# Will this change to a Trainium2 kernel pass its check?

The kernel runs 4 model parts in a row (falcon, t5enc, olmo, t5dec) on the 8 cores of one Trainium2 chip. It is written with Tile and Bass and kept as a source tree under src/, which a build step joins into one file. The check builds it, runs it in the instruction-level simulator with the race detector on, and compares the outputs with a reference. The source before the change passes.

## The change

~~~diff
--- a/src/common/handover.py
+++ b/src/common/handover.py
@@ -9,8 +9,8 @@
     ex.broadcast(name, x, src, BY_SENDER, group)
 def tokens_to_all(ex, name, x, src, group=None):
     ex.broadcast(name, x, src, SPREAD, group)
-def own_tokens(ex, name, own, src):
-    ex.exchange(name, own, src, TOKENS)
+def own_tokens(ex, name, own, src, group=None):
+    ex.exchange(name, own, src, TOKENS, group)
 def own_columns(engine, out, x, pid):
     engine.tensor_copy(out, x[:, bass.ds(pid * CW, CW)])
 def on_rank0(tc, engine, emit):
--- a/src/olmo/stages.py
+++ b/src/olmo/stages.py
@@ -22,10 +22,10 @@
     first_loads(s)
     make_constants(s)
     s.const.make("identf", "causal", "onesf")
-def load_ahead(s, keys_values):
+def load_ahead(s, keys):
     s.stream.load([half_load(s, 4), half_load(s, 5)], gate=[s.prog.next_x.behind])
-    keys_values()
-    s.wo_load = wo_load(s)
+    keys()
+    s.stream.load([wo_load(s)])
     ffn_tiles(s)
 def start(s):
     s.x, s.xown = s.prog.next_x.rows, s.prog.next_x.own
@@ -85,7 +85,7 @@
     act, dve = s.nc.scalar.copy, s.nc.vector.tensor_copy
     fill("squares")
     qk_scales(s)
-    load_ffn(s, [s.wo_load, *s.gu_loads[:2]], s.ssq_all[:])
+    load_ffn(s, s.gu_loads[:2], s.ssq_all[:])
     kh = [scale_keys(s, i, s.kr[i]) for i in range(NT)]
     qh = [scale_queries(s, i, s.qr[i]) for i in range(NT)]
     open_scores(s, 0)
@@ -122,20 +122,23 @@
     send_mix(s, 1, mt)
     s.ex.settle("rows")
     make_late_constants(s)
-def output_projection(s, fill):
+def output_projection(s, fill, values, stores):
     s.ys = []
     x_part(s, 0)
     fill("mixed")
     for i in range(NT):
         s.ys.append(o_project(s, i))
-        s.ex.broadcast(f"y{i}", s.y_all[i][:], s.ys[i][:], BY_SENDER, group="sends")
-    s.ex.arrive("y0")
-    load_ffn(s, s.gu_loads[2:], s.y_all[0][:])
+        s.ex.exchange(f"y{i}", s.y_all[i][:], s.ys[i][:], BY_SENDER, group="sends")
+    load_ffn(s, s.gu_loads[2:6], s.y_all[0][:])
+    values()
+    s.stream.load(s.gu_loads[6:8])
+    stores()
+    s.stream.load(s.gu_loads[8:])
     for one in s.down_loads:
         s.stream.load([one])
     s.plan.leave(0)
     fill("rows")
-def hidden(s, share):
+def hidden(s):
     act, dve = s.nc.scalar.copy, s.nc.vector.tensor_copy
     y_norm(s, 0)
     for q, evac in enumerate((act, act, dve, dve)):
@@ -144,11 +147,9 @@
     gate_up_open(s, early)
     gate_up(s, early, range(0, 2), slice(0, P))
     x_part(s, 1)
-    s.ex.arrive("y1", hold=True)
     y_norm(s, 1)
     for q, evac in enumerate((act, act, dve, dve)):
         y_part(s, 1, q, evac)
-    share()
     gate_up(s, early, range(0, 2), slice(P, T))
     gate_up_open(s, late)
     gate_up(s, late, range(0, 2))
--- a/src/schedule.py
+++ b/src/schedule.py
@@ -13,13 +13,12 @@
     ("t5enc", t5enc.hidden, ("olmo", olmo.load_half), ("t5dec", t5dec.load_source)),
     ("olmo", olmo.early),
     ("t5enc", t5enc.rows),
-    ("olmo", olmo.load_ahead, ("t5dec", t5dec.load_keys_values)),
-    ("t5enc", t5enc.last_stores),
+    ("olmo", olmo.load_ahead, ("t5dec", t5dec.load_keys)),
     ("olmo", olmo.queries_keys_values),
     ("olmo", olmo.attention, ("t5dec", t5dec.fill)),
-    ("olmo", olmo.output_projection, ("t5dec", t5dec.fill)),
+    ("olmo", olmo.output_projection, ("t5dec", t5dec.fill), ("t5dec", t5dec.load_values), ("t5enc", t5enc.last_stores)),
     ("t5dec", t5dec.early),
-    ("olmo", olmo.hidden, ("t5dec", t5dec.share)),
+    ("olmo", olmo.hidden),
     ("t5dec", t5dec.early_rest),
     ("olmo", olmo.down_and_rows, ("t5dec", t5dec.fill)),
     ("t5dec", t5dec.load_behind_x),
--- a/src/t5dec/config.py
+++ b/src/t5dec/config.py
@@ -20,15 +20,15 @@
 UNITS_OLMO = dict(
     squares="T0.5.7 T1.4.6 T2.5.7 T3.4.6",
     mixed="K0.6",
-    rows="K1.4 V0.5 V1.4",
-    last="A0 K2.3 V2.0",
+    rows="K1.4 K2.5 K3.4",
+    last="A0 V0.3 V1.0",
 )
-UNITS_A = "K3"
-UNITS_B = "V3 X0 K4 G0 K5"
-UNITS_C = ("V4", "K6 K7 V5")
+UNITS_A = "V2"
+UNITS_B = "V3 X0 G0 *4"
+UNITS_C = ("K4", "K5 K6 K7 V4 V5")
 UNITS_X = ("v6 w6", "v7 w7", "", "")
 WARM_K, WARM_V = 1, 2
 WARM_MIX2, WARM_U2 = 13, 7
 DESC_BUSY, DESC_FREE = 1024, 8192
-DOWN_FIRST, DOWN_REST = (4,), (0, 1, 2, 3, 5, 6, 7)
+DOWN_AHEAD, DOWN_BEHIND = (0, 1, 2), (3, 4, 5, 6, 7)
 
--- a/src/t5dec/plan.py
+++ b/src/t5dec/plan.py
@@ -1,13 +1,13 @@
 from src.common.arena import Plan
 from src.common.config import CW, D, KB, KD, P
 from src.common.stream import by_rows, one_row
-from src.t5dec.config import DOWN_FIRST, DOWN_REST, FL, RT
+from src.t5dec.config import DOWN_AHEAD, FL, RT
 SBUF = {
     **{f"{name}{n}": 76 + 4 * n for n in range(4) for name in ("mem", "memT")},
     **{f"memT{n}": 4 * n - 16 for n in range(4, RT)},
     "wck": 56, "wcv": 64, "kT": 72, "v": 176,
     "wv": 152, "wq": 160, "wk": 168, "wo": 195, "wcq": 180, "g_a_row": 16, "g_c_row": 203, "g_m_row": 203.5,
-    "x_squares": 52, "mix1_all": 136, "u1_all": 140, "u2_all": 144, "mix2_all": 188, "outg": 132, "hid_all": 56,
+    "x_squares": 52, "mix1_all": 136, "u1_all": 140, "u2_all": 144, "mix2_all": 188, "outg": 176, "hid_all": 56,
     "wco": 92, "wg0": 100, "wu0": 105, "wg1": 110, "wu1": 115,
     "wg2": 160, "wu2": 165, "wg3": 170, "wu3": 152,
     **{f"wd{n}": at for n, at in enumerate((20, 22.5, 25, 27.5, 120, 157, 0, 2.5))},
@@ -34,9 +34,9 @@
 def first_loads(st):
     return row(st, "g_a", D) + row(st, "g_c", CW) + row(st, "g_m", CW)
 def next_loads(st):
-    return square(st, "wco") + ffn(st, 0) + ffn(st, 1) + w_down(st, DOWN_FIRST)
+    return square(st, "wo") + square(st, "wcq") + square(st, "wco") + ffn(st, 0)
 def last_loads(st):
-    return ffn(st, 2) + ffn(st, 3) + w_down(st, DOWN_REST)
+    return ffn(st, 1) + ffn(st, 2) + ffn(st, 3) + w_down(st, DOWN_AHEAD)
 def ffn(st, n):
     slots = lambda src: by_rows(st.ins[src])[:, 4 * n : 4 * n + 4, :]
     return [st.filled(f"{name}{n}", [P, 4, FL], slots(src)) for name, src in (("wg", "w_gate"), ("wu", "w_up"))]
--- a/src/t5dec/project.py
+++ b/src/t5dec/project.py
@@ -37,6 +37,6 @@
     for m in range(2):
         ps = st.bank("x2n", [P, P], n=m)
         st.nc.tensor.transpose(ps[:], xT[:, m, :], st.const.identf[:])
-        st.nc.vector.tensor_copy(out=cols[:, m, :], in_=ps[:])
+        st.copied = st.nc.vector.tensor_copy(out=cols[:, m, :], in_=ps[:])
     return xn
 
--- a/src/t5dec/stages.py
+++ b/src/t5dec/stages.py
@@ -5,13 +5,13 @@
 from src.common.pe import accumulate, project_T
 from src.common.program import Layer
 from src.t5dec.config import (
-    DESC_BUSY, DESC_FREE, HALF, KF, RT, S, T, UNITS_A, UNITS_B, UNITS_C, UNITS_OLMO, WARM_K, WARM_MIX2, WARM_U2, WARM_V,
-    half,
+    DESC_BUSY, DESC_FREE, DOWN_BEHIND, HALF, KF, RT, S, T, UNITS_A, UNITS_B, UNITS_C, UNITS_OLMO, WARM_K, WARM_MIX2, WARM_U2,
+    WARM_V, half,
 )
 from src.t5dec.cross import cross_attention
 from src.t5dec.ffn import down_matmuls, ffn_banks, ffn_hidden, ffn_matmuls
 from src.t5dec.memory import OWN_TILES, share_tiles, units
-from src.t5dec.plan import UNIT_BANKS, first_loads, last_loads, mem, next_loads, plan, square
+from src.t5dec.plan import UNIT_BANKS, first_loads, last_loads, mem, next_loads, plan, square, w_down
 from src.t5dec.project import gained_residual, project_residual, residual_by_token, square_row
 from src.t5dec.selfatt import (
     act_copy, broadcast_tokens, dve_scaled, self_mix, self_probT, self_qk, self_scores, self_softmax, self_v,
@@ -27,28 +27,27 @@
         project_T(self.nc, out, weight, x, then=self.ex.forget_all, **how)
 def load_source(st, n):
     st.stream.load(mem(st, n), desc=DESC_BUSY)
-def load_keys_values(st):
+def load_keys(st):
     st.tile("kT", [P, 2, S])
     st.tile("v", [P, RT, CW])
-    st.stream.load(mem(st, OWN_TILES - 1) + square(st, "wck") + square(st, "wcv"), desc=DESC_BUSY)
+    st.stream.load(mem(st, OWN_TILES - 1) + square(st, "wck"))
+def load_values(st):
+    st.stream.load(square(st, "wcv"))
 def fill(st, place):
     units(st, UNITS_OLMO[place])
-def share(st):
-    share_tiles(st, range(OWN_TILES))
 def early(st):
     st.stream.load(first_loads(st) + square(st, "wv"), desc=DESC_FREE)
 def early_rest(st):
     st.stream.load(square(st, "wq") + square(st, "wk"), desc=DESC_FREE)
-    st.stream.load(square(st, "wo") + square(st, "wcq"), desc=DESC_BUSY)
 def load_behind_x(st):
     st.stream.load(next_loads(st), gate=st.prog.next_x.rows, desc=DESC_BUSY)
-def open_block(st):
+def landing_zones(st):
     names = ("mix1_all", "u1_all", "u2_all")
     st.mix1_all, st.u1_all, st.u2_all = (st.tile(name, [P, KD, T]) for name in names)
     st.mix2_all = st.tile("mix2_all", [P, 2, KD, HALF])
     st.rows1, st.rows2 = (st.tile(name, [N_CORES, T], F32) for name in ("rows1", "rows2"))
     st.arriving = [st.mix1_all, st.u1_all, st.rows1, st.mix2_all, st.u2_all, st.rows2]
-    st.ex.open(16, st.arriving)
+    st.ex.land(*st.arriving)
 def flat(t):
     return t[:].rearrange("p k t -> p (k t)")
 def part(t, n):
@@ -69,10 +68,11 @@
     pT, rq = self_v(st, lambda: self_probT(st, prob, sums))
     st.keep_warm(WARM_V, 0)
     mix1 = self_mix(st, pT, rq)
-    open_block(st)
-    st.ex.exchange("mix1", flat(st.mix1_all), flat(mix1), SPREAD, group="mix1")
+    landing_zones(st)
+    st.ex.exchange("self", flat(st.mix1_all), flat(mix1), SPREAD, group="sends")
+    share_tiles(st, range(OWN_TILES))
     units(st, UNITS_B)
-    st.ex.settle("mix1")
+    st.ex.settle("sends")
     def send_u1(m, u):
         if m == 1:
             st.ex.exchange("u1", flat(st.u1_all), flat(u), SPREAD)
@@ -84,6 +84,7 @@
     st.ex.exchange("q1", st.rows1[:], square_row(st, "o", sq1)[:], ROWS)
     st.x1g = gained_residual(st, "x1g", st.x1, g_m)
     units(st, UNITS_C[1])
+    st.ex.settle("shared")
 def cross(st):
     st.stream.load(last_loads(st), gate=[st.u1_all[:]], desc=DESC_FREE)
     cross_attention(st, st.u1_all, st.rows1, lambda a, mix2: st.ex.exchange(
@@ -95,6 +96,7 @@
     x2, sq2 = project_residual(st, "co", "wco", parts, st.x1, st.x1g, st.t["g_m"], send_u2)
     st.ex.exchange("q2", st.rows2[:], square_row(st, "co", sq2)[:], ROWS)
     st.x2n = residual_by_token(st, x2)
+    st.stream.load(w_down(st, DOWN_BEHIND), after=st.copied, desc=DESC_BUSY)
     st.keep_warm(WARM_U2, 3)
 def feed_forward(st):
     st.hid_all = st.tile("hid_all", [P, KF, T])
--- a/src/t5enc/config.py
+++ b/src/t5enc/config.py
@@ -10,7 +10,7 @@
 N_SN, N_PB, N_PT = 2, 4, 8
 N_XY = 3
 N_HID = 4
-N_OUT = 4
+N_SEND = 3
 SSQ_GROUPS = ((0,), (1,), (2, 3), (4, 5))
 N_NEXT = 2
 def input_shard_spec():
--- a/src/t5enc/ffn.py
+++ b/src/t5enc/ffn.py
@@ -4,7 +4,7 @@
 from src.common.handover import columns_to_all, own_tokens, store_rows, to_rank0
 from src.common.norms import times_rows
 from src.common.pe import accumulate, project_T, turns
-from src.t5enc.config import NF, NT, N_NEXT, N_OUT
+from src.t5enc.config import NF, NT, N_NEXT, N_SEND
 from src.t5enc.oproj import ffn_columns, ssq_group
 def gate_up(e, i, j, bank):
     weight = lambda k, half: (e.w_g, e.w_u)[half][k // 8][:, k % 8, block(j)]
@@ -15,7 +15,7 @@
 def gelu(e, g, gu):
     return e.nc.scalar.activation(out=g[:], in_=gu[:, 0:P], func=ACTF.Gelu_apprx_tanh)
 def multiplied(e, i, j, g, gu):
-    return e.nc.vector.tensor_tensor(e.hid[i % 3][:, block(j)], g[:], gu[:, P : 2 * P], ALU.mult)
+    return e.nc.vector.tensor_tensor(e.hid[i % N_SEND][:, block(j)], g[:], gu[:, P : 2 * P], ALU.mult)
 def ffn_up(e, i, j):
     bank = e.next_bank()
     gate_up(e, i, j, bank)
@@ -31,7 +31,7 @@
         ("pe", NF): [*e.w_g, *e.w_u, e.xy[i]],
         ("dve", NF): [*banks, e.rb2[i % 2]],
         ("act", NF): [],
-        ("mul", NF): [*e.gu, *e.gl, e.hid[i % 3]],
+        ("mul", NF): [*e.gu, *e.gl, e.hid[i % N_SEND]],
     }
     if i + 1 < NT:
         done["mul", 3] = [e.ssq[ssq_group(i + 1)], e.sst[(i + 1) % 2]]
@@ -49,7 +49,7 @@
 def send_hid(e, i):
     land = e.hid_all[i] = e.tile(f"hid_all{i}", [P, 8, NF * P])
     e.ex.land(land)
-    e.ex.broadcast(f"hid{i}", land[:], e.hid[i % 3][:], BY_SENDER)
+    e.ex.broadcast(f"hid{i}", land[:], e.hid[i % N_SEND][:], BY_SENDER, group=f"hidden{i % N_SEND}")
     e.nc.gpsimd.nop()
     e.ex.forget(f"hid{i}", e.ex.arrive(f"hid{i}"))
 def down(e, i, lo, hi):
@@ -60,15 +60,15 @@
     forget = lambda inst: e.ex.forget(f"hid{i}", inst)
     accumulate(nc, bank[:, lo:hi], pairs, start=False, then=forget, skip_group_check=True)
     copy = nc.vector.tensor_copy if i == NT - 1 and hi == CW else nc.scalar.copy
-    copy(e.outp[i % N_OUT][:, lo:hi], bank[:, lo:hi])
+    copy(e.outp[i][:, lo:hi], bank[:, lo:hi])
 def send_out(e, i, lo, hi):
-    src = e.outp[i % N_OUT][:, lo:hi]
+    src = e.outp[i][:, lo:hi]
     if lo == 0:
         e.rows[i] = e.tile(f"rows{i}", [P, 8, CW])
         e.ex.land(e.rows[i])
     if i < N_NEXT:
-        columns_to_all(e.ex, f"rows{i}", e.rows[i][:], src)
-        own_tokens(e.ex, f"own{i}", e.own[:, i, :], src)
+        columns_to_all(e.ex, f"rows{i}", e.rows[i][:], src, group="rows")
+        own_tokens(e.ex, f"own{i}", e.own[:, i, :], src, group="rows")
     else:
         piece = (src, lambda rank: e.rows[i][:, rank, lo:hi])
         to_rank0(e.ex, {f"rows{i}": range(8)}, [piece], wait=hi == CW, group="rows")
--- a/src/t5enc/plan.py
+++ b/src/t5enc/plan.py
@@ -3,7 +3,7 @@
 from src.common.config import BF16, CW, D, F32, KB, KD, P, block
 from src.common.stream import Load, by_blocks, by_rows
 from src.t5enc.config import (
-    DH, FC, HEADS, NB, NF, NT, N_HID, N_NEXT, N_OUT, N_PB, N_PT, N_SN, N_XY, SSQ_GROUPS, STRIP, T,
+    DH, FC, HEADS, NB, NF, NT, N_HID, N_NEXT, N_PB, N_PT, N_SEND, N_SN, N_XY, SSQ_GROUPS, STRIP, T,
 )
 SBUF = dict(
     w_g=0,
@@ -35,7 +35,7 @@
     for names, size in (
         (("gu0", "gu1", "gu2"), 4 * P), (("gl0", "gl1", "gl2"), 2 * P), (("rb2_0", "rb2_1"), 4 * P),
         (("hid0", "hid1", "hid2"), 10 * P), (("sst0", "sst1"), 512),
-        ([f"outp{n}" for n in range(N_OUT)], 2 * CW),
+        ([f"outp{n}" for n in range(NT)], 2 * CW),
     ):
         for name in names:
             fixed[name], at = at, at + size
@@ -95,5 +95,5 @@
     e.pb, e.pt = e.tiles("pb", N_PB, [P, T]), e.tiles("pt", N_PT, [P, T])
 def ffn_tiles(e):
     e.gu, e.gl, e.rb2 = e.tiles("gu", 3, [P, 2 * P]), e.tiles("gl", 3, [P, P]), e.tiles("rb2_", 2, [P, P], F32)
-    e.hid, e.outp, e.sst = e.tiles("hid", 3, [P, NF * P]), e.tiles("outp", N_OUT, [P, CW]), e.tiles("sst", 2, [P, 256])
+    e.hid, e.outp, e.sst = e.tiles("hid", N_SEND, [P, NF * P]), e.tiles("outp", NT, [P, CW]), e.tiles("sst", 2, [P, 256])
 
--- a/src/t5enc/stages.py
+++ b/src/t5enc/stages.py
@@ -6,7 +6,7 @@
 from src.common.planner import dve_us
 from src.common.program import Layer
 from src.t5enc.attention import attend, normalize, scores, softmax, transpose_mix, transpose_p
-from src.t5enc.config import DH, NF, NT, N_NEXT, T
+from src.t5enc.config import DH, NF, NT, N_NEXT, N_SEND, T
 from src.t5enc.ffn import down, ffn_unit, ffn_up, send_hid, send_out, store_out
 from src.t5enc.oproj import ffn_columns, ffn_row, ffn_row_on_pool, ffn_stats, project_o, residual_t, send_xy
 from src.t5enc.plan import (
@@ -45,7 +45,7 @@
         own_columns(e.nc.gpsimd, e.xs[:, i, :], e.x[i], e.prog.pid(e.nc.gpsimd))
 def attention(e):
     attention_tiles(e)
-    e.ex.open(49, [*e.mix, *e.xy, *e.ssq, e.own])
+    e.ex.open(67, [*e.mix, *e.xy, *e.ssq, e.own])
     attention_banks(e)
     e.ring = e.banks(RINGS["attention"])
     e.s = [e.bank("s", [P, 1024], n=n) for n in range(2)]
@@ -156,6 +156,8 @@
     def unit(i):
         if i == 1:
             ffn_row(e, i)
+        if i >= N_SEND:
+            e.ex.settle(f"hidden{i % N_SEND}")
         ffn_unit(e, i)
         if i + 1 < NT:
             ffn_stats(e, i + 1)
~~~

## Review

The change touches placement, exchange groups and load order of three layers. Which files does src/ hold?

~~~text
$ wc -l src/*
     1 src/NAME
   206 src/build.py
    49 src/common/arena.py
    16 src/common/attention.py
    15 src/common/config.py
    42 src/common/constants.py
   134 src/common/exchange.py
    24 src/common/gated.py
    41 src/common/handover.py
    33 src/common/norms.py
    27 src/common/order.py
    42 src/common/pe.py
   131 src/common/planner.py
    59 src/common/program.py
    41 src/common/routes.py
    58 src/common/stream.py
   121 src/falcon/attention.py
    20 src/falcon/config.py
    81 src/falcon/down.py
   105 src/falcon/ln1.py
    45 src/falcon/mlp.py
    76 src/falcon/oproj.py
    18 src/falcon/plan.py
   118 src/falcon/qkv.py
    65 src/falcon/stages.py
   127 src/falcon/start.py
    10 src/main.py
    60 src/olmo/attention.py
    19 src/olmo/config.py
    51 src/olmo/ffn.py
    36 src/olmo/final.py
    51 src/olmo/oproj.py
    61 src/olmo/plan.py
    48 src/olmo/qkv.py
    42 src/olmo/spreads.py
   199 src/olmo/stages.py
    37 src/schedule.py
    33 src/t5dec/config.py
   106 src/t5dec/cross.py
    34 src/t5dec/ffn.py
    61 src/t5dec/memory.py
    45 src/t5dec/plan.py
    41 src/t5dec/project.py
   111 src/t5dec/selfatt.py
   136 src/t5dec/stages.py
    41 src/t5enc/attention.py
    21 src/t5enc/config.py
    78 src/t5enc/ffn.py
    63 src/t5enc/oproj.py
    98 src/t5enc/plan.py
    63 src/t5enc/qkv.py
   171 src/t5enc/stages.py
  3411 total
~~~

src/ holds 52 files, with the exchange code in src/common/exchange.py. The change alters groups, removes arrive calls and opens no block in t5dec. How do open and land count?

~~~text
$ cat -n src/common/exchange.py | sed -n '1,80p'
1	from contextlib import ExitStack
2	import concourse.bass as bass
3	from concourse import mybir
4	from src.common.config import CHIP, ENG, N_CORES
5	from src.common.routes import ARMS, address, mask_of, rank_of
6	BY_SENDER = dict(repeat="R p f -> S p R f")
7	ROWS = dict(repeat="R p f -> S (R p) f")
8	SPREAD = dict(repeat="R (i j) f -> S (R i) (j f)", sizes={"i": 16, "j": 8})
9	TOKENS = dict(rearrange="R (S t) c -> S (t R) c")
10	TOKENS_STACKED = dict(rearrange="R (S t) c -> S (R t) c")
11	TOKENS_BY_SENDER = dict(rearrange="R (S t) c -> S t R c")
12	OWN_SENDS = "own sends"
13	class Group:
14	    def __init__(self, slot):
15	        self.slot, self.due, self.sources = slot, dict.fromkeys(range(N_CORES), 0), {r: [] for r in range(N_CORES)}
16	class Exchange:
17	    def __init__(self, tc):
18	        self.tc, self.cc = tc, None
19	    def open(self, slots, landing, alternate=False):
20	        self.close()
21	        self.landing, self.block = [t[:] for t in landing], ExitStack()
22	        self.cc = self.block.enter_context(
23	            self.tc.collective(
24	                replica_groups=CHIP, sems=slots, shared_outs=self.landing, alternate_barrier_sems=alternate
25	            )
26	        )
27	        self.slots, self.owed, self.groups, self.sent = {}, {}, {}, {}
28	    def close(self):
29	        if self.cc is not None:
30	            self.settle_all()
31	            assert len(self.slots) == len(self.cc.sems) and not self.owed, (len(self.slots), list(self.owed))
32	            self.block.close()
33	            self.cc = None
34	    def land(self, *tiles):
35	        self.landing.extend(t[:] for t in tiles)
36	    def slot(self, name):
37	        if name not in self.slots:
38	            assert len(self.slots) < len(self.cc.sems), f"{name}: the block has {len(self.slots)} semaphores"
39	            self.slots[name] = self.cc.sems[len(self.slots)]
40	        return self.slots[name]
41	    def _group(self, name):
42	        if name not in self.groups:
43	            self.groups[name] = Group(self.slot(("settled", name)))
44	        return self.groups[name]
45	    def _owe(self, name, rank, count, aps):
46	        counts, zones = self.owed.setdefault(name, (dict.fromkeys(range(N_CORES), 0), []))
47	        counts[rank] += count
48	        zones.extend(ap for ap in aps if not any(ap is one for one in zones))
49	    def broadcast(self, name, dst, src, pattern, group=None):
50	        one = group and self._group(group)
51	        count = self.cc.remote_dma_broadcast_einops(
52	            dst, src, remote_sem=self.slot(name), local_sem=one.slot if one else None, **pattern
53	        )
54	        trigger = self.cc.last_trigger.ins
55	        self.sent.setdefault(name, []).append(trigger)
56	        self.tc.add_to_no_dep_group(OWN_SENDS, trigger)
57	        for rank in range(N_CORES):
58	            self._owe(name, rank, count, [dst])
59	            if one:
60	                one.due[rank] += self.tc.nc.gpsimd.remote_dma_broadcast_local_sem_inc
61	                one.sources[rank].append(src)
62	    def send(self, plan, group=None, then=None, engines=(ENG.Pool,), forget=False):
63	        one, seen = group and self._group(group), set()
64	        steps = {rank: plan(rank) for rank in range(N_CORES)}
65	        for rank, sends in steps.items():
66	            for name, moves in sends:
67	                self.slot(name)
68	                for lanes, _, dsts in moves:
69	                    for to, dst in dsts:
70	                        self._owe(name, to, len(lanes), [dst])
71	        for arm in self.tc.SwitchCoreId(list(engines), n=ARMS):
72	            rank = rank_of(arm)
73	            for name, moves in steps[rank]:
74	                transfers, taken = [], 0
75	                for lanes, src, dsts in moves:
76	                    mask = mask_of(lanes)
77	                    assert not mask & taken, (name, rank, lanes)
78	                    taken |= mask
79	                    to = []
80	                    for core, dst in dsts:
~~~

What do the remaining lines 81 to 134 define for waits and settling?

~~~text
$ cat -n src/common/exchange.py | sed -n '81,134p'
81	                        rid, pnc = address(arm, core, mask)
82	                        to.append(bass.Dst(dst, rid=rid, pnc=pnc, write_sem=self.slot(name).sem))
83	                    transfers.append(bass.RemoteDMATransfer(dma_engine_mask=mask, srcs=[src], dsts=to))
84	                    if one and rank not in seen:
85	                        one.sources[rank].append(src)
86	                sent = self.cc.remote_dma_fused(transfers, local_sem=one.slot if one else None)
87	                if forget:
88	                    self.tc.declare_no_dep(sent.ins, group=OWN_SENDS, reason="no bytes in common with them")
89	                if one and rank not in seen:
90	                    one.due[rank] += taken.bit_count()
91	            seen.add(rank)
92	            if then:
93	                then(rank)
94	    def arrive(self, name, aps=None, hold=False):
95	        counts, zones = self.owed.pop(name)
96	        assert len(set(counts.values())) == 1, (name, counts)
97	        return self.cc.wait_inc(
98	            self.slot(name), counts[0], acquire=zones if aps is None else aps, block_collective=hold
99	        )
100	    def arrive_at(self, rank, name, aps):
101	        return self.cc.wait_inc(self.slot(name), self.owed[name][0][rank], acquire=aps)
102	    def forget_owed(self, names):
103	        for name in names:
104	            self.owed.pop(name, None)
105	    def exchange(self, name, dst, src, pattern, group=None):
106	        self.broadcast(name, dst, src, pattern, group)
107	        return self.arrive(name)
108	    def settle(self, name):
109	        group = self.groups[name]
110	        due, group.due = group.due, dict.fromkeys(range(N_CORES), 0)
111	        sources, group.sources = group.sources, {r: [] for r in range(N_CORES)}
112	        if len(set(due.values())) == 1:
113	            every = []
114	            for ap in (ap for r in range(N_CORES) for ap in sources[r]):
115	                if not any(ap is one for one in every):
116	                    every.append(ap)
117	            self._settled(group, due[0], every)
118	        elif any(due.values()):
119	            for arm in self.tc.SwitchCoreId([ENG.Pool], n=ARMS):
120	                self._settled(group, due[rank_of(arm)], sources[rank_of(arm)])
121	    def _settled(self, group, count, sources):
122	        if count:
123	            self.cc.wait_inc(group.slot, count, acquire_for_writing=sources, block_collective=True)
124	    def settle_all(self):
125	        for name in self.groups:
126	            self.settle(name)
127	    def forget(self, name, inst):
128	        for trigger in self.sent[name]:
129	            every = mybir.DependencyQuery.ANY_SYNC
130	            self.tc.declare_no_dep(inst.ins, trigger, query=every, reason="the arrivals cover this core's own block")
131	        return inst
132	    def forget_all(self, inst):
133	        self.tc.declare_no_dep(inst.ins, group=OWN_SENDS, reason="the arrivals cover this core's own block")
134	        return inst
~~~

Lines 36 to 44 give a slot per name and per group, and line 31 asserts at close that the count equals the block size; settling waits hold the collective. In which order does src/schedule.py run the stages, and what follows t5dec?

~~~text
$ cat -n src/schedule.py | sed -n '1,37p'
1	from functools import partial
2	from src.common.program import program
3	from src.falcon import stages as falcon
4	from src.olmo import stages as olmo
5	from src.t5dec import stages as t5dec
6	from src.t5enc import stages as t5enc
7	LAYERS = {"falcon": falcon.Falcon, "t5enc": t5enc.Encoder, "olmo": olmo.Decoder, "t5dec": t5dec.CrossDecoder}
8	STAGES = (
9	    ("falcon", falcon.up_to_hidden),
10	    ("falcon", falcon.down_and_rows, ("t5enc", t5enc.plan_early)),
11	    ("t5enc", t5enc.start),
12	    ("t5enc", t5enc.attention),
13	    ("t5enc", t5enc.hidden, ("olmo", olmo.load_half), ("t5dec", t5dec.load_source)),
14	    ("olmo", olmo.early),
15	    ("t5enc", t5enc.rows),
16	    ("olmo", olmo.load_ahead, ("t5dec", t5dec.load_keys_values)),
17	    ("t5enc", t5enc.last_stores),
18	    ("olmo", olmo.queries_keys_values),
19	    ("olmo", olmo.attention, ("t5dec", t5dec.fill)),
20	    ("olmo", olmo.output_projection, ("t5dec", t5dec.fill)),
21	    ("t5dec", t5dec.early),
22	    ("olmo", olmo.hidden, ("t5dec", t5dec.share)),
23	    ("t5dec", t5dec.early_rest),
24	    ("olmo", olmo.down_and_rows, ("t5dec", t5dec.fill)),
25	    ("t5dec", t5dec.load_behind_x),
26	    ("t5dec", t5dec.self_attention, ("olmo", olmo.last_rows)),
27	    ("t5dec", t5dec.cross),
28	    ("t5dec", t5dec.feed_forward),
29	)
30	def run_layers(tc, ins, outs):
31	    with program(tc, ins, outs) as prog:
32	        layers = {name: layer(prog) for name, layer in LAYERS.items()}
33	        for name, stage, *guests in STAGES:
34	            with tc.nc.named_scope(stage.__name__):
35	                stage(layers[name], *(partial(work, layers[guest]) for guest, work in guests))
36	    for layer in layers.values():
37	        layer.plan.check()
~~~

src/schedule.py lines 8 to 29 show last_stores ran before olmo.queries_keys_values. At which offsets of src/t5dec/plan.py do outg, wcv, wd0 to wd7 and hid_all lie?

~~~text
$ cat -n src/t5dec/plan.py | sed -n '1,45p'
1	from src.common.arena import Plan
2	from src.common.config import CW, D, KB, KD, P
3	from src.common.stream import by_rows, one_row
4	from src.t5dec.config import DOWN_FIRST, DOWN_REST, FL, RT
5	SBUF = {
6	    **{f"{name}{n}": 76 + 4 * n for n in range(4) for name in ("mem", "memT")},
7	    **{f"memT{n}": 4 * n - 16 for n in range(4, RT)},
8	    "wck": 56, "wcv": 64, "kT": 72, "v": 176,
9	    "wv": 152, "wq": 160, "wk": 168, "wo": 195, "wcq": 180, "g_a_row": 16, "g_c_row": 203, "g_m_row": 203.5,
10	    "x_squares": 52, "mix1_all": 136, "u1_all": 140, "u2_all": 144, "mix2_all": 188, "outg": 132, "hid_all": 56,
11	    "wco": 92, "wg0": 100, "wu0": 105, "wg1": 110, "wu1": 115,
12	    "wg2": 160, "wu2": 165, "wg3": 170, "wu3": 152,
13	    **{f"wd{n}": at for n, at in enumerate((20, 22.5, 25, 27.5, 120, 157, 0, 2.5))},
14	    **{f"cs_p{n}": 76 + 2 * n for n in range(4)}, **{f"cs_pT{n}": 84 + 2 * n for n in range(4)},
15	    **{f"{name}{n}": 180 + 0.5 * (3 * n + i) for n in range(5) for i, name in enumerate(("gs", "gl", "us"))},
16	}
17	BANKS = dict(
18	    g_a=5, hT=(4, 5), qsT=2, rsb1=5, ksT=3, ss=(2, 3), vs=2, ss_r=4, ss_p=5, ss_m=4,
19	    v=0, xs=5, g_c=5, g_m=4, o=(2, 3), o_row=4,
20	    qc=(2, 3), rs2=4, cs=((4, 6), (2, 4)), cs_p=((1, 6), (1, 2)), cs_m=(7, 3), cs_x=(0, 6), co=(2, 4), co_row=5,
21	    x2n=(0, 1), ff=(2, 4, 5, 6, 7), ff_up=3, rs3=0, rsb3=1, down=(0, 1),
22	)
23	UNIT_BANKS = (0, 1)
24	def plan():
25	    fixed = {name: int(at * KB) for name, at in SBUF.items()}
26	    small = [(124, 128), (148, 152), (192, 195), (204, 204.875), (30, 52)]
27	    return Plan(fixed, [(int(lo * KB), int(hi * KB)) for lo, hi in small], BANKS)
28	def square(st, name):
29	    return [st.filled(name, [P, KD, CW], by_rows(st.ins[name[0] + "_" + name[1:]]))]
30	def row(st, name, width):
31	    return [st.filled(f"{name}_row", [1, width], one_row(st.ins[name]))]
32	def mem(st, n):
33	    return [st.filled(f"mem{n}", [P, D], st.ins["mem"][P * n : P * n + P, :])]
34	def first_loads(st):
35	    return row(st, "g_a", D) + row(st, "g_c", CW) + row(st, "g_m", CW)
36	def next_loads(st):
37	    return square(st, "wco") + ffn(st, 0) + ffn(st, 1) + w_down(st, DOWN_FIRST)
38	def last_loads(st):
39	    return ffn(st, 2) + ffn(st, 3) + w_down(st, DOWN_REST)
40	def ffn(st, n):
41	    slots = lambda src: by_rows(st.ins[src])[:, 4 * n : 4 * n + 4, :]
42	    return [st.filled(f"{name}{n}", [P, 4, FL], slots(src)) for name, src in (("wg", "w_gate"), ("wu", "w_up"))]
43	def w_down(st, parts):
44	    src = by_rows(st.ins["w_down"])
45	    return [st.filled(f"wd{n}", [P, 5, CW], src[:, 5 * n : 5 * n + 5, :]) for n in parts]
~~~

What remains in src/t5dec/stages.py from line 99: where are wd, outg and hid_all used?

~~~text
$ cat -n src/t5dec/stages.py | sed -n '99,136p'
99	def feed_forward(st):
100	    st.hid_all = st.tile("hid_all", [P, KF, T])
101	    st.outg = st.tile("outg", [P, N_CORES, CW])
102	    st.arriving.append(st.hid_all)
103	    st.ex.land(st.hid_all, st.outg)
104	    ffn_banks(st)
105	    even, odd = list(range(0, KD, 2)), list(range(1, KD, 2))
106	    ffn_matmuls(st, 0, st.u2_all, even)
107	    ffn_matmuls(st, 1, st.u2_all, even)
108	    rs3 = token_inv_rms(st, "rs3", st.rows2)
109	    ffn_matmuls(st, 0, st.u2_all, odd)
110	    rsb = broadcast_tokens(st, "rsb3", rs3)
111	    for n in range(5):
112	        if n == 1:
113	            ffn_matmuls(st, n, st.u2_all, odd)
114	        elif n > 1:
115	            ffn_matmuls(st, n, st.u2_all, even + odd)
116	        hid = ffn_hidden(st, n, rsb)
117	        st.ex.exchange(f"h{n}", part(st.hid_all, n), hid[:], SPREAD)
118	    dps = [st.bank("down", [P, P], n=h) for h in range(2)]
119	    for n in range(5):
120	        down_matmuls(st, n, dps, st.hid_all)
121	    seen = [st.t[f"{name}{n}"] for name, parts in (("wg", 4), ("wu", 4), ("wd", 8)) for n in range(parts)]
122	    see(st.nc.sync, [t[:] for t in [*seen, *st.arriving, st.t["wco"]]])
123	    res = st.tile("res", [P, CW])
124	    for h in range(2):
125	        cols = slice(P * h, P * h + P)
126	        st.nc.vector.tensor_tensor(out=res[:, cols], in0=dps[h][:], in1=st.x2n[:, cols], op=ALU.add)
127	    rows_to_rank0(st, res)
128	def rows_to_rank0(st, res):
129	    def piece(h):
130	        cols = slice(P * h, P * h + P)
131	        return res[:, cols], lambda rank: st.outg[:, rank, cols]
132	    def stores(ranks):
133	        lo, hi = ranks[0], ranks[-1] + 1
134	        return [(st.prog.outs[3][:, CW * lo : CW * hi], st.outg[:, lo:hi, :].rearrange("t r c -> t (r c)"))]
135	    sets = {"out0": range(0, 4), "out1": range(4, N_CORES)}
136	    to_rank0(st.ex, sets, [piece(h) for h in range(2)], stores=stores)
~~~

Where does src/olmo/plan.py place its tiles, and what is the order of gu_loads?

~~~text
$ cat -n src/olmo/plan.py | sed -n '1,61p'
1	from src.common.arena import X_AT, Plan
2	from src.common.config import CW, D, KB, KD, P, block
3	from src.common.stream import Load, by_blocks, one_row
4	from src.olmo.config import E, F, LOAD_DEPTH
5	SBUF = dict(
6	    xT=0,
7	    w_q0=32, w_q1=36, w_k0=40, w_k1=44, w_v0=48, w_v1=52, comb=112, ang4=113,
8	    prob0=32, prob1=33, qh0=35, kh0=35.5, qh1=36, kh1=36.5, wo=168,
9	    x2T=32, hT=40, part=44, yn0=44, yn1=48,
10	    wg0=92, wu0=96, wg1=100, wu1=104, wg2=108, wu2=112, wg3=116, wu3=120, wg4=124,
11	    wu4=148, wg5=152, wu5=156, wg6=160, wu6=168,
12	    wd0=92, wd1=100, wd2=108, wd3=116,
13	    mix_all1=132, part_all0=136,
14	    late=140,
15	)
16	LANDING = dict(y_all0=4160, y_all1=4160, y_own0=544, y_own1=544, ssq_all=512, part_all1=4 * KB)
17	BANKS = dict(
18	    xt=(4, 5, 6, 7), q=(0, 2), k=(1, 3), v=(4, 5), ang=3, gb=(1, 2), gm=7, st=6,
19	    tot=6, keys=(0, 4), queries=(1, 7), sc=((2, 3), (6, 0)), pt=((4, 1), (4, 5)), mx=((2, 3), (6, 7)),
20	    x2=((0, 1, 2, 3), (6, 7, 4, 5)), y=((4, 5), (6, 7)), gu=range(8),
21	    dn=(((0,), (1,), (2,), (3,)), ((5,), (6,), (7, 2), (5, 3))),
22	    oss=(6, 0), ft=(7, 2), fo=(4, 1),
23	)
24	def plan():
25	    fixed, at = {name: int(at * KB) for name, at in SBUF.items()}, 180 * KB
26	    fixed["mix_all0"] = X_AT["t5dec"]
27	    for name, size in LANDING.items():
28	        fixed[name], at = at, at + size
29	    return Plan(fixed, [(8 * KB, 20 * KB), (at, 204 * KB + 896), (20 * KB, 31 * KB)], BANKS)
30	def half_load(s, n):
31	    m, h = ("w_q", "w_k", "w_v")[n // 2], n % 2
32	    one = s.filled(f"{m}{h}", [P, 8, CW], s.ins[m].rearrange("(h p k) n -> h p k n", p=P, k=8)[h])
33	    s.w |= {(m, 8 * h + k): one.tile[:, k, :] for k in range(8)}
34	    return one
35	def first_loads(s):
36	    ins = s.ins
37	    s.grow, s.gm8, s.ang4 = s.tile("grow", [1, 3, CW]), s.tile("gm8", [8, CW]), s.tile("ang4", [64, 2, 4, 64])
38	    loads = [Load(s.grow, one_row(ins[m]), s.grow[:, j, :]) for j, m in enumerate(("g_qn", "g_kn", "g_a2"))]
39	    loads.append(Load(s.gm8, ins["g_m2"].rearrange("(b c) -> b c", b=8)))
40	    angles = lambda m: ins[m].rearrange("(a b) e -> a b e", b=4)
41	    loads += [Load(s.ang4, angles(m), s.ang4[:, j, :, :]) for j, m in enumerate(("cos", "sin"))]
42	    s.stream.load(loads)
43	def wo_load(s):
44	    one = s.filled("wo", [P, KD, CW], s.ins["w_o"].rearrange("(h e) n -> e h n", e=E))
45	    s.wo = one.tile
46	    return one
47	def ffn_tiles(s):
48	    s.wgu, s.wgu_tile, s.gu_loads = {}, {}, []
49	    views = [s.ins[m].rearrange("(r p i) n -> p r i n", p=P, i=2) for m in ("w_gate", "w_up")]
50	    cuts = (0, 1, 2, 3, 4, 5, 6, 8)
51	    for lo, hi in zip(cuts, cuts[1:]):
52	        for j in range(2):
53	            s.gu_loads.append(s.filled(f"w{'gu'[j]}{lo}", [P, hi - lo, 2, F], views[j][:, lo:hi, :, :]))
54	            t = s.gu_loads[-1].tile
55	            for r in range(lo, hi):
56	                s.wgu[j, r], s.wgu_tile[j, r] = t[:, r - lo, :, :], t
57	    src = by_blocks(s.ins["w_down"])
58	    s.down_loads = s.filled_parts("wd", 4, [P, 2, D], lambda q: src[:, block(q, 2), :])
59	    s.wd = [one.tile for one in s.down_loads]
60	def load_ffn(s, loads, gate):
61	    s.stream.load(loads, depth=LOAD_DEPTH, gate=[gate])
~~~

At which bytes does src/t5enc/plan.py place outp and its neighbours, and how large are the regions?

~~~text
$ cat -n src/t5enc/plan.py | sed -n '1,80p'
1	from concourse import bass
2	from src.common.arena import X_AT, Plan
3	from src.common.config import BF16, CW, D, F32, KB, KD, P, block
4	from src.common.stream import Load, by_blocks, by_rows
5	from src.t5enc.config import (
6	    DH, FC, HEADS, NB, NF, NT, N_HID, N_NEXT, N_OUT, N_PB, N_PT, N_SN, N_XY, SSQ_GROUPS, STRIP, T,
7	)
8	SBUF = dict(
9	    w_g=0,
10	    strips=20,
11	    w_u=56,
12	    w_o=76, qt=84, kt=87,
13	    w_k=92, w_q=100, w_v=108,
14	    xt=116,
15	    w_d=164,
16	)
17	MIX = 92 * KB
18	HID = (116 * KB, 126 * KB, 92 * KB, 102 * KB)
19	XYRAW = 136 * KB
20	SN = X_AT["olmo"]
21	PB = SN + N_SN * T * 4
22	PT = PB + N_PB * T * 2
23	BANKS = dict(pt=(0, 1), o=2, s=(4, 6))
24	RINGS = dict(start=(4, 5, 2, 3, 0, 1, 6, 7), attention=(3,), hand_over=(4, 5, 6, 7, 3), ffn=range(8))
25	def plan():
26	    fixed = {name: at * KB for name, at in SBUF.items()}
27	    for i in range(6):
28	        fixed |= {f"xy{i}": X_AT["t5enc"] + 4 * KB * i, f"mix{i}": MIX + 4 * KB * i, f"rows{i}": SN + 4 * KB * i}
29	        fixed[f"hid_all{i}"] = HID[i % N_HID]
30	    fixed |= {f"sn{n}": SN + T * 4 * n for n in range(N_SN)}
31	    fixed |= {f"pb{n}": PB + T * 2 * n for n in range(N_PB)}
32	    fixed |= {f"pt{n}": PT + T * 2 * n for n in range(N_PT)}
33	    fixed |= {"junk": PT, "xyraw": XYRAW}
34	    at = 20 * KB
35	    for names, size in (
36	        (("gu0", "gu1", "gu2"), 4 * P), (("gl0", "gl1", "gl2"), 2 * P), (("rb2_0", "rb2_1"), 4 * P),
37	        (("hid0", "hid1", "hid2"), 10 * P), (("sst0", "sst1"), 512),
38	        ([f"outp{n}" for n in range(N_OUT)], 2 * CW),
39	    ):
40	        for name in names:
41	            fixed[name], at = at, at + size
42	    fixed |= {"g_a": 204 * KB, "own": X_AT["olmo own"]}
43	    rest = [(204 * KB + 32, 204 * KB + 896), (184 * KB, 189 * KB), (90 * KB, 92 * KB)]
44	    return Plan(fixed, [(189 * KB, 204 * KB), *rest], BANKS)
45	def plan_first_loads(e, host, after):
46	    halves = e.filled_parts("w_k", 2, [P, 8, CW], lambda n: by_rows(e.ins["w_k"])[:, block(n, 8), :], "w_k")
47	    g_a = e.filled("g_a", [P, KD], e.ins["g_a"][:].rearrange("(p j) -> p j", p=P))
48	    w_q, w_v = (e.filled(name, [P, KD, CW], by_rows(e.ins[name])) for name in ("w_q", "w_v"))
49	    e.w_k, e.g_a, e.w_q, e.w_v = [one.tile for one in halves], g_a.tile, w_q.tile, w_v.tile
50	    order = dict(w_k0=(0.5, halves[0]), w_k1=(0.5, halves[1]), g_a=(0.01, g_a), w_q=(1.0, w_q), w_v=(1.0, w_v))
51	    return {
52	        name: host.load(f"t5enc.{name}", mbytes, [one], [after], prio=55) for name, (mbytes, one) in order.items()
53	    }
54	def weight(e, which, k, cols):
55	    return e.w_k[k // 8][:, k % 8, cols] if which == "w_k" else {"w_q": e.w_q, "w_v": e.w_v}[which][:, k, cols]
56	def rest_loads(e):
57	    ins = e.ins
58	    strip = lambda h: bass.AP(ins["pos_bias"], h * NB, [[1, P], [1, STRIP]])
59	    loads = e.filled_parts("strip", HEADS, [P, STRIP], strip, "strips")
60	    e.bias = [one.tile for one in loads]
61	    e.g_m = e.tile("g_m", [P, 2])
62	    with e.nc.allow_non_contiguous_dma(reason="256 gains, 2 per partition"):
63	        e.stream.load([*loads, Load(e.g_m, ins["g_m"][:].rearrange("(m p) -> p m", p=P))])
64	    rows = ins["w_o"][:, :].rearrange("(r p j) n -> p r j n", p=P, j=2)
65	    loads = [e.filled("w_o", [P, KD, CW], rows, lambda t: t[:].rearrange("p (r j) n -> p r j n", j=2))]
66	    halves = lambda key, k, n, name: e.filled_parts(
67	        key, 2, [P, k, n], lambda half: by_blocks(ins[name][block(half, k * P), :]), key
68	    )
69	    w_g, w_u, w_d = halves("w_g", 8, FC, "w_gate"), halves("w_u", 8, FC, "w_up"), halves("w_d", 4 * NF, CW, "w_down")
70	    e.stream.load([*loads, w_g[0], w_u[0], w_g[1], w_u[1], *w_d])
71	    e.w_o = loads[0].tile
72	    e.w_g, e.w_u, e.w_d = ([one.tile for one in w] for w in (w_g, w_u, w_d))
73	def early_tiles(e):
74	    t = lambda name, shape, dtype=BF16: e.tile(name, [P, *shape], dtype)
75	    e.v, e.ssqcol, e.colf = t("v", [NT, HEADS, DH + 1]), e.tiles("ssqcol", 2, [P, 32]), t("colf", [32], F32)
76	    e.ssq = [t(f"ssq_in{n}", [8 * 32 * len(group)]) for n, group in enumerate(SSQ_GROUPS)]
77	    e.flip, e.g_af = t("flip", [P]), t("g_af", [KD], F32)
78	def start_tiles(e):
79	    t = lambda name, shape, dtype=BF16: e.tile(name, [P, *shape], dtype)
80	    e.x = e.prog.next_x.rows
~~~

t5enc outp, with 6 tiles of 512 bytes after 8192 bytes from 20 KB, now ends at 31 KB; SN follows X_AT. How does src/common/arena.py place tiles and choose small ones?

~~~text
$ cat -n src/common/arena.py | sed -n '1,49p'
1	from concourse import mybir
2	from src.common.config import BF16, F32, KB, P
3	SBUF_BYTES = 212_480
4	BANK, BANKS = 2048, 8
5	CONST_AT = 209_792
6	X_AT = {"t5enc": 32 * KB, "olmo": 140 * KB, "olmo own": 31 * KB, "t5dec": 128 * KB}
7	def size_of(shape, dtype):
8	    size = mybir.dt.size(dtype)
9	    for n in shape[1:]:
10	        size *= n
11	    return -(-size // 32) * 32
12	class Plan:
13	    def __init__(self, fixed, small, banks=()):
14	        self.fixed, self.free, self.placed = fixed, [list(stretch) for stretch in small], {}
15	        self.banks = dict(banks)
16	        self.asked = set()
17	    def check(self):
18	        entries = {*self.fixed, *(("bank", name) for name in self.banks)}
19	        assert self.asked >= entries, entries - self.asked
20	    def leave(self, n):
21	        self.free[n][0] = self.free[n][1]
22	    def place(self, key, size):
23	        self.asked.add(key)
24	        if key in self.fixed:
25	            return self.fixed[key]
26	        if key not in self.placed:
27	            stretch = next((s for s in self.free if s[0] + size <= s[1]), None)
28	            assert stretch, f"no {size} bytes left for {key}: {self.free}"
29	            self.placed[key] = stretch[0]
30	            stretch[0] += size
31	        return self.placed[key]
32	class Banks:
33	    def __init__(self, arena, order):
34	        self.arena, self.order, self.turn = arena, list(order), 0
35	    def next(self, shape, dtype=F32, name="turn"):
36	        index = self.order[self.turn % len(self.order)]
37	        self.turn += 1
38	        return self.arena.bank(f"{name}_b{index}", index, shape, dtype)
39	class Arena:
40	    def __init__(self, sbuf, psum):
41	        self.sbuf, self.psum = sbuf, psum
42	    def tile(self, plan, name, shape, dtype=BF16, key=None, plus=0, bufs=1):
43	        size = size_of(shape, dtype)
44	        at = plan.place(key or name, size * bufs) + plus
45	        assert shape[0] <= P and at + size * bufs <= SBUF_BYTES, (name, at, size)
46	        return self.sbuf.tile(list(shape), dtype, name=name, offset=at, bufs=bufs)
47	    def bank(self, name, index, shape, dtype=F32):
48	        assert index * BANK + size_of(shape, dtype) <= BANKS * BANK, (name, index)
49	        return self.psum.tile(list(shape), dtype, name=name, offset=BANK * index)
~~~

Fixed offsets come from Plan.place, and t5enc own starts at 31 KB, exactly where outp now ends. settle for hidden0 to hidden2 of units 3 to 5 is left to settle_all at close, and hid lies at 23.25 to 27 KB, on bytes of wd1 and wd2. Does a later tile wait for uses traced after it?

~~~text
$ grep -rnE 'last (use|access|reader)|releas.*(tile|slot)|overlap.*(tile|alloc)|stale|offset=' docs
(library or docs, not printed)
~~~

The docs grep pointed to docs/trainium-docs/programming-models/02-tile.md lines 29 to 69. Does a tile placed on bytes of an older tile wait for a settle marker traced later?

~~~text
$ cat -n docs/trainium-docs/programming-models/02-tile.md | sed -n '44,76p'
(library or docs, not printed)
~~~

For tiles placed with offset=, 02-tile.md says that a first write waits for the last use of tiles written earlier on its bytes. Which calls of settle stand in the whole of src/, and does one besides settle_all at close reach the hidden groups of units 3 to 5?

~~~text
$ grep -rnE 'settle\(|settle_all\(|_settled\(|exchange\.(close|open)|N_OUT|wd[0-9{]' src
src/common/exchange.py:30:            self.settle_all()
src/common/exchange.py:108:    def settle(self, name):
src/common/exchange.py:117:            self._settled(group, due[0], every)
src/common/exchange.py:120:                self._settled(group, due[rank_of(arm)], sources[rank_of(arm)])
src/common/exchange.py:121:    def _settled(self, group, count, sources):
src/common/exchange.py:124:    def settle_all(self):
src/common/exchange.py:126:            self.settle(name)
src/common/program.py:30:        prog.exchange.close()
src/common/planner.py:129:    def settle(self, name, group, sent, us, prio):
src/common/planner.py:131:        return self.op(name, {"pool": (0.1, self.scoped(name, lambda: self.ex.settle(group)))}, [a], prio)
src/t5dec/stages.py:75:    st.ex.settle("mix1")
src/t5dec/plan.py:13:    **{f"wd{n}": at for n, at in enumerate((20, 22.5, 25, 27.5, 120, 157, 0, 2.5))},
src/t5dec/plan.py:45:    return [st.filled(f"wd{n}", [P, 5, CW], src[:, 5 * n : 5 * n + 5, :]) for n in parts]
src/t5dec/ffn.py:33:        one = (hid_all[:, 8 * n + s, :], st.t[f"wd{k // 5}"][:, k % 5, P * h : P * h + P])
src/olmo/stages.py:123:    s.ex.settle("rows")
src/olmo/plan.py:12:    wd0=92, wd1=100, wd2=108, wd3=116,
src/falcon/stages.py:42:            after.append(k.settle(f"settle_h2_{s - 1}", "h2", k.h2_in[s - 1], 8.0, 8.5))
src/falcon/stages.py:49:    k.ex.settle_all()
src/falcon/stages.py:64:    k.ex.settle_all()
src/falcon/ln1.py:104:        k.x_read.append(k.settle(f"settle_{tag}", tag, self.share[tag], 22.0, 8.5))
src/t5enc/config.py:13:N_OUT = 4
src/t5enc/plan.py:6:    DH, FC, HEADS, NB, NF, NT, N_HID, N_NEXT, N_OUT, N_PB, N_PT, N_SN, N_XY, SSQ_GROUPS, STRIP, T,
src/t5enc/plan.py:38:        ([f"outp{n}" for n in range(N_OUT)], 2 * CW),
src/t5enc/plan.py:98:    e.hid, e.outp, e.sst = e.tiles("hid", 3, [P, NF * P]), e.tiles("outp", N_OUT, [P, CW]), e.tiles("sst", 2, [P, 256])
src/t5enc/ffn.py:7:from src.t5enc.config import NF, NT, N_NEXT, N_OUT
src/t5enc/ffn.py:63:    copy(e.outp[i % N_OUT][:, lo:hi], bank[:, lo:hi])
src/t5enc/ffn.py:65:    src = e.outp[i % N_OUT][:, lo:hi]
~~~

The grep shows no other settle for hidden0 to hidden2: beside the new one for units 3 to 5, close at program.py line 30 settles them through settle_all. That the marker counts as a use of hid is likely, not seen. Does the check report a deadlock, as the tile rule suggests?

## Verdict

1. send_hid now counts its completions in groups hidden0 to hidden2. Before, it had no group.
2. The new settle before units 3 to 5 covers the sends of units 0 to 2. The grep of settle shows no later call for the sends of units 3 to 5. The open(16) that closed the block opened in t5enc.attention is gone, so settle_all runs at program.py line 30, after feed_forward.
3. hid0 to hid2 start at 20 KB + 1536 + 768 + 1024 bytes = 23.25 KB and end at 27 KB (3840 bytes). wd1 and wd2 (22.5 and 25 KB, each 2.5 KB) overlap these bytes and are loaded in cross; wd0 ends at 22.5 KB, below them.
4. The marker names hid in acquire_for_writing. By 02-tile.md line 48, with offset= the first write of a tile waits for the last use of tiles written earlier on the same bytes. If the marker is a use, the wd loads wait for it; it stands on Pool behind the final sends, which need down_matmuls (ffn.py line 33) and wd. That cycle weighs most.
5. Late stores: rows2 to rows5 (148 to 164 KB) are stored before gu_loads[8:] is loaded; closed.
6. outp ends at 31 KB, where own starts; settle("rows") in olmo.attention follows; closed.
7. outg on v (176 KB) rests on exchange causality; open, lighter. The total of 67 slots is open.

Forecast: deadlock.

## The check

~~~text
tile_stack_falcon_t5_olmo_t5dec.py: 50 modules, 3260 lines
E   concourse.bass_interp.DeadlockException: Deadlock detected!
E   Tile pts11_19203 (needed by I-19211, InstTensorCopy from src/olmo/attention.py:53) is waiting for a slot of tag 'offset=23808 bytes=512 bufs=1 align_bytes=32' of pool 'arena' (bufs=1); live tiles on the bytes of that tag's free slots: hid0_15212.
E   Tile mixT1_19212 (needed by I-19216, InstTensorCopy from src/olmo/attention.py:59) is waiting for a slot of tag 'offset=24320 bytes=512 bufs=1 align_bytes=32' of pool 'arena' (bufs=1); live tiles on the bytes of that tag's free slots: hid0_15212.
E   If tiles on the same bytes must be live at the same time, give one of them other bytes, for example with offset= or a larger ring window.
Core 0 deadlocked waiting for tile slot pts11_19203 (space=SB, bytes=65536, tag=Some("offset=23808 bytes=512 bufs=1 align_bytes=32_arena_95")) in I-19211
Core 0 deadlocked waiting for tile slot mixT1_19212 (space=SB, bytes=65536, tag=Some("offset=24320 bytes=512 bufs=1 align_bytes=32_arena_95")) in I-19216
(cores stuck: [0]; every core's waits and its program are in check.log)
1 failed
~~~

## Finding the cause

Yes: Tile's scheduler reports a deadlock. The olmo tiles pts11 and mixT1 wait for hid0, before wd1 and wd2 come into play. If the three hidden groups are settled at the end of t5enc.rows, does the changed kernel build and pass?

Tile's scheduler finds no slot for pts11 (offset 23808) and mixT1 (offset 24320) of olmo, because hid0 is still live on these bytes; src/olmo/attention.py lines 53 and 59 write them. The change gives the broadcast in send_hid the groups hidden0 to hidden2. The new settle in unit covers units 0 to 2 only, for i >= N_SEND. The sends of units 3 to 5 stay due, and the next settle of these groups is settle_all from exchange.close at src/common/program.py line 30. Its marker names hid0 in acquire_for_writing, so hid0 keeps its bytes until that marker at the end, while the stages before it need pts11 and mixT1. The group argument added in send_hid sets this off, with no settle behind unit 5.

~~~diff
--- a/src/t5enc/stages.py
+++ b/src/t5enc/stages.py
@@ -60,6 +60,8 @@
     run(HIDDEN, e.steps)
 def rows(e):
     run(ROWS, e.steps)
+    for n in range(N_SEND):
+        e.ex.settle(f"hidden{n}")
     e.prog.next_x = NextX([e.rows[i][:].rearrange("p r c -> p (r c)") for i in range(N_NEXT)], e.own)
     e.prog.next_x.behind = e.hid_all[NT - 1][:]
 def last_stores(e):
~~~

The three hid tiles end their use in t5enc.rows, so pts11 and mixT1 should find their bytes free and the deadlock named here should go away. The check likely passes; the later settle of the group sends is the likeliest place for a second fault.

~~~text
tile_stack_falcon_t5_olmo_t5dec.py: 50 modules, 3262 lines
Relative error of output 0 in the simulator: 4.741e-03
Relative error of output 1 in the simulator: 6.352e-03
Relative error of output 2 in the simulator: 7.200e-03
Relative error of output 3 in the simulator: 8.164e-03
1 passed
~~~

## Why

The change puts the broadcasts of send_hid in src/t5enc/ffn.py into the groups hidden0 to hidden2. Its new settle covers units 0 to 2; the sends of units 3 to 5 stayed due until settle_all, reached from exchange.close at src/common/program.py line 30. That late wait names hid0 in acquire_for_writing. Tile's scheduler reported a deadlock at the build: pts11 and mixT1, written in src/olmo/attention.py, waited for bytes that hid0 still held. Settling the three groups after run(ROWS) in src/t5enc/stages.py was the one edit, and the check then passed. To carry away: in these versions the later olmo tiles got hid0's bytes with ungrouped hid broadcasts or with the groups settled in t5enc.rows, and did not when the last settle was left to close.

Read before the verdict: src/common/exchange.py:1-80, src/common/exchange.py:81-134, src/schedule.py:1-37, src/t5dec/plan.py:1-45, src/t5dec/stages.py:99-136, src/olmo/plan.py:1-61, src/t5enc/plan.py:1-80, src/common/arena.py:1-49, docs/trainium-docs/programming-models/02-tile.md:44-76.
